# Will this change to a Trainium2 kernel pass its check?

The kernel runs 3 model parts in a row (qwen306, citri, f5) on the 8 cores of one Trainium2 chip. It is written with Tile and Bass and kept as a source tree under src/, which a build step joins into one file. The check builds it, runs it in the instruction-level simulator with the race detector on, and compares the outputs with a reference. The source before the change passes.

## The change

~~~diff
--- a/src/citri/conv.py
+++ b/src/citri/conv.py
@@ -17,11 +17,12 @@
     work = stat[:OWN, 8:20].rearrange("p (n s) -> p n s", s=6)
     row_stats(k, stat[:OWN, 0:2], halves, work)
     inv_sqrt(k, stat[:OWN, 2:3], stat[:OWN, 1:2], EPS)
+    filler(1)
     mean, scale, move = stat[:OWN, 0:1], stat[:OWN, 2:3], stat[:OWN, 3:4]
     low, high = halves
     nc.vector.scalar_tensor_tensor(move, mean, -1.0, scale, ALU.mult, ALU.mult)
     nc.vector.tensor_scalar(z[:, :384], low, mean, scale, ALU.subtract, ALU.mult)
     nc.scalar.activation(z[:, 384:], high, ACT.Identity, bias=move, scale=scale)
     features(k, B_HT, z, ht, lambda t: k.vec.col(name("g_a", b), t), lambda t: k.vec.col(name("b_a", b), t), "ht")
-    filler(1)
+    filler(2)
 
--- a/src/citri/entry.py
+++ b/src/citri/entry.py
@@ -42,13 +42,11 @@
     gone = sent(k)
     x.receive(0)
     f_mod.add_one(k)
-    q_ffn.rest(k, last_ones, range(3, 9))
-    f_rows.prepare(k)
-    q_ffn.rest(k, last_ones, range(9, 24))
+    f_rows.columns(k)
+    q_ffn.rest(k, last_ones, range(3, 20))
     x.close()
     before, after = neighbours(k, flat, 0)
     nc.vector.tensor_copy(xt[:, :, :HALO], before)
     nc.vector.tensor_copy(xt[:, :, HALO + OWN : WIDE], after)
-    q_ffn.end(k, last_ones)
-    k.stream.fill(2, gone)
+    return last_ones, gone
 
--- a/src/common/stream.py
+++ b/src/common/stream.py
@@ -2,7 +2,7 @@
 from src.common.types import BF16, P, row_bytes
 SLOT = 8192
 RUN = 1024
-SLOTS, EXTRA = 12, (4, 1, 1)
+SLOTS, EXTRA = 12, (4, 2)
 def plan(p, first, grown, shrunk, last):
     p.add("ring", [P, SLOT // 2], BF16, first, last, copies=SLOTS)
     for i, stages in enumerate(zip(grown, shrunk)):
--- a/src/f5/config.py
+++ b/src/f5/config.py
@@ -10,7 +10,7 @@
 COLS = ("core_a", "core_b", "hbm")
 SHARDS = {f"f5_{w}": (None, COLS) for w in ("w_q", "w_k", "w_v", "w_mod")} | {f"f5_{b}": (COLS,) for b in ("b_q", "b_k", "b_v", "b_mod")}
 WIDE = 3 * HEADS * HEAD
-B_MOD, B_SUM, B_ROWS, B_WIDE, B_TRIG, B_FOLD = 7, (3, 4), 2, (3, 4), (3, 4), (0, 1)
+B_MOD, B_SUM, B_ROWS, B_WIDE, B_TRIG, B_FOLD = 7, (3, 4), 2, (3, 4), (3, 4), (1, 2)
 B_QKV, B_SPREAD, B_TURN, B_VT, B_Y1 = (0, 1, 2), 6, (3, 4), 5, 7
 B_S, B_TOP, B_ST, B_PV, B_MIX = ((0, 1, 5, 7), (0, 1, 6, 0)), 7, (3, 4, 5, 2), (0, 1), 6
 B_PROJ, B_PAIR, B_H2, B_UP, B_HT, B_DOWN = (0, 1), 3, (2, 5), (4, 6), (3, 5), (0, 1)
--- a/src/f5/plan.py
+++ b/src/f5/plan.py
@@ -57,10 +57,11 @@
 DOWNS = (0, 2, 1, 3)
 def mod_loads():
     return [Load(f"f.mod{i}", "f5_w_mod", (512 * i, 512 * i + 512), (0, 768)) for i in range(2)]
+def qkv_loads():
+    return [Load("f.wqkv", parts=[Part(f"f5_w_{w}", (0, WIDTH), (0, 128), 128 * i) for i, w in enumerate("qkv")])]
 def loads():
     rows = (0, WIDTH)
-    out = [Load("f.wqkv", parts=[Part(f"f5_w_{w}", rows, (0, 128), 128 * i) for i, w in enumerate("qkv")])]
-    out += [Load(f"f.wo{i}", "f5_w_o", (512 * i, 512 * i + 512), rows) for i in range(2)]
+    out = [Load(f"f.wo{i}", "f5_w_o", (512 * i, 512 * i + 512), rows) for i in range(2)]
     out += [Load(f"f.up{i}", "f5_w_up", (256 * i, 256 * i + 256), (0, HIDDEN)) for i in range(4)]
     out += [Load(f"f.down{i}", "f5_w_down", (512 * i, 512 * i + 512), rows) for i in DOWNS]
     return out
--- a/src/f5/rows.py
+++ b/src/f5/rows.py
@@ -3,14 +3,18 @@
 from src.f5.config import B_ROWS, B_WIDE, HALF, KT, OWN
 from src.f5.mod import vector
 NAMES = ("gate2", "bias2", "gate5", "bias5")
-def prepare(k):
+def columns(k):
     nc, cols = k.nc, k.sb("f.cols")
     for i, (m, bias) in enumerate(((2, "f5_b_o"), (5, "f5_b_down"))):
         nc.vector.tensor_copy(cols[:, 16 * i : 16 * i + 8], vector(k, m))
         nc.vector.tensor_tensor(cols[:, 16 * i + 8 : 16 * i + 16], vector(k, m), k.vec.col(bias, 0, KT), ALU.mult)
-    ps, rows = k.bank(B_ROWS, [32, P], F32, "rows"), k.sb("f.rows")
-    nc.tensor.transpose(ps[:], cols[:], k.consts.ident32[:])
-    nc.gpsimd.memset(rows[:], 0.0)
+    k.nc.gpsimd.memset(k.sb("f.rows")[:], 0.0)
+def turn(k):
+    ps = k.bank(B_ROWS, [32, P], F32, "rows")
+    k.nc.tensor.transpose(ps[:], k.sb("f.cols")[:], k.consts.ident32[:])
+    return ps
+def split(k, ps):
+    nc, rows = k.nc, k.sb("f.rows")
     nc.vector.tensor_copy(rows[:32, 0, :], ps[:])
     nc.vector.tensor_tensor(rows[:32, 1, :], ps[:], rows[:32, 0, :], ALU.subtract)
 def pick(k, v):
--- a/src/qwen306/ffn.py
+++ b/src/qwen306/ffn.py
@@ -55,7 +55,6 @@
         for name in (f"q.{w}{j}{half}" for w in ("gate", "up") for half in range(2)):
             k.stream.done(name)
         k.stream.eager = False
-    k.stream.fill(3)
 def feed(k, ps, n, a, b):
     w = k.stream.take(f"q.down{n // 4}")[:, n % 4, a:b]
     return k.nc.tensor.matmul(ps[:], lhsT=k.sb("q.hidt", n // 4)[:, n % 4, :], rhs=w, start=n == 0, stop=n == 4 * BLOCKS - 1)
--- a/src/qwen306/pipeline.py
+++ b/src/qwen306/pipeline.py
@@ -18,12 +18,12 @@
     qkv.leave(k, 0, ps)
     boot.turn_rows(k)
     qkv.scales(k, 0)
-    qkv.turn_x(k, 2, B_XT[2])
+    k.stream.fill(SLOTS, qkv.turn_x(k, 2, B_XT[2]))
     ps = qkv.project(k, 1, B_EARLY[2])
     boot.turn_columns(k)
     qkv.row_square(k, 1)
     qkv.leave(k, 1, ps)
-    k.stream.fill(SLOTS, qkv.turn_x(k, 3, B_XT[0]))
+    qkv.turn_x(k, 3, B_XT[0])
     ps = qkv.project(k, 2, B_EARLY[0])
     qkv.rope(k, 0)
     qkv.scales(k, 1)
@@ -83,10 +83,9 @@
             step(k, j)
             if j == 1:
                 k.stream.grow(0)
-                k.stream.fill(3)
+                k.stream.fill(4)
             if j == 3:
                 k.stream.grow(1)
-                k.stream.grow(2)
                 proj.send_early(k, x)
         attn.turn_mix(k, TILES - 1)
         proj.send_late(k, x)
--- a/src/schedule.py
+++ b/src/schedule.py
@@ -42,7 +42,7 @@
     first, last = STAGES[0], STAGES[-1]
     consts.plan(p, first, last)
     vectors.plan(p, sheets, first, last)
-    stream.plan(p, first, ("q_attn", "q_late", "q_late"), ("q_ffn", "q_ffn", "c_1"), last)
+    stream.plan(p, first, ("q_attn", "q_late"), ("q_ffn", "q_ffn"), last)
     warm.plan(p, first, last)
     q_plan.buffers(p)
     c_plan.buffers(p)
@@ -56,7 +56,7 @@
         k.arena = Arena(make_plan(sheets), sbuf, psum)
         k.vec = vectors.Vectors(k, sheets)
         q, c = q_plan.loads(), [(c_plan.ups(b), c_plan.downs(b)) for b in range(2)]
-        loads = q[:4] + f_plan.mod_loads() + q[4:] + sum(c[0], []) + sum(c[1], []) + f_plan.loads()
+        loads = q[:4] + f_plan.mod_loads() + q[4:] + sum(c[0], []) + f_plan.qkv_loads() + sum(c[1], []) + f_plan.loads()
         k.stream = stream.Stream(k, loads)
         boot(k)
         f5(k, citri(k, qwen(k)))
@@ -96,26 +96,32 @@
     return x
 def citri(k, x):
     with k.tc.manual_schedule(engines={ENG.PE, ENG.Activation, ENG.DVE, ENG.Pool}):
-        c_entry.enter(k, x)
+        last_ones, gone = c_entry.enter(k, x)
         banks, wide = c_conv.open_banks(k), []
         c_conv.convolve(k, 0, banks, k.sb("c.xt"))
         for b in range(2):
             x = c_squeeze.open_exchange(k, b, [] if b else [q_out.arrivals(k)])
             c_squeeze.half_scale(k, b)
-            def filler(late):
-                if late == b == 0:
-                    wide.extend(f_rows.pick(k, v) for v in range(2))
-                    f_rows.leave(k, 0, wide[0])
-                    warm.hold(k, c_config.B_HT[0], 3)
-                elif b == 0:
-                    f_rows.leave(k, 1, wide[1])
-                elif not late:
-                    wide.append(f_rows.pick(k, 3))
-                    f_rows.leave(k, 3, wide[3])
-                    warm.hold(k, c_config.B_HT[0], 4)
-                else:
-                    f_fold.clear(k)
-                    c_squeeze.residual(k, gate, y)
+            def filler(step):
+                if step == 0 and b == 0:
+                    wide.append(f_rows.turn(k))
+                    q_ffn.rest(k, last_ones, range(20, 24))
+                    warm.hold(k, c_config.B_HT[1], 6)
+                elif step == 0:
+                    f_rows.leave(k, 2, f_rows.pick(k, 2))
+                    warm.hold(k, c_config.B_HT[0], 5)
+                elif step == 1 and b == 0:
+                    f_rows.split(k, wide[0])
+                    f_rows.leave(k, 0, f_rows.pick(k, 0))
+                elif step == 2:
+                    f_rows.leave(k, 2 * b + 1, f_rows.pick(k, 2 * b + 1))
+                    if b == 0:
+                        q_ffn.end(k, last_ones)
+                        k.stream.fill(4, gone)
+                    else:
+                        f_fold.clear(k)
+                        c_squeeze.residual(k, gate, y)
+                        f_fold.weights(k)
             c_conv.norm(k, b, banks, filler)
             if b == 0:
                 q_out.send(k, x)
@@ -126,16 +132,11 @@
             if b == 0:
                 moves, banks = f_fold.moves(k) + biases.moves(k, "f.bup", [("f5_b_up", 0)]), c_conv.open_banks(k)
                 c_conv.convolve(k, 1, banks, k.sb("c.xt"), last=False)
-                k.stream.fill(3, gone)
+                k.stream.fill(5, gone)
                 stream.burst(k, "small2", moves)
-                k.stream.fill(1)
-                wide.append(f_rows.pick(k, 2))
-                f_rows.leave(k, 2, wide[2])
+                warm.hold(k, c_config.B_HOLD, 3)
             else:
-                k.stream.shrink(2)
-                f_fold.weights(k)
-                f_fold.corrections(k)
-                f_fold.tables(k)
+                warm.hold(k, c_config.B_HOLD, 10)
             x.close()
             c_squeeze.pool(k, b)
             gate = c_squeeze.gate(k, b)
@@ -148,10 +149,12 @@
             c_squeeze.final(k, gate, y, tiles)
             f_entry.send(k, x, part)
         f_entry.note(k, x)
-        warm.hold(k, f_config.B_VT, 10)
         k.stream.fill(6, sent(k))
         c_out.share(k, x)
         f_qkv.preset(k)
+        f_fold.corrections(k)
+        f_fold.tables(k)
+        warm.hold(k, f_config.B_VT, 4)
     return x
 def f5(k, x):
     with k.tc.manual_schedule(engines={ENG.PE, ENG.Activation, ENG.DVE, ENG.SP, ENG.Pool}):
~~~

## Review

The diff moves q_ffn.rest, q_ffn.end, the f_rows steps and the stream fills, and changes B_FOLD and the ring extras. Starting from the hunks of src/schedule.py: in what order do the stages run before the change, and in which of them do the ring extras grow and shrink?

~~~text
$ cat -n src/schedule.py | sed -n '32,111p'
32	def make_sheets():
33	    one, two = vectors.Sheet("one", "q_proj"), vectors.Sheet("two", "q_proj")
34	    for b, sheet in enumerate((one, two)):
35	        for what, n in c_config.VECTORS:
36	            sheet.add(c_config.name(what, b), n)
37	    for v, n in f_config.VECTORS:
38	        two.add(v, n)
39	    return [one, two]
40	def make_plan(sheets):
41	    p = Plan(STAGES)
42	    first, last = STAGES[0], STAGES[-1]
43	    consts.plan(p, first, last)
44	    vectors.plan(p, sheets, first, last)
45	    stream.plan(p, first, ("q_attn", "q_late", "q_late"), ("q_ffn", "q_ffn", "c_1"), last)
46	    warm.plan(p, first, last)
47	    q_plan.buffers(p)
48	    c_plan.buffers(p)
49	    f_plan.buffers(p)
50	    p.pack()
51	    return p
52	def run(tc, ins, outs):
53	    k = Ctx(tc, ins, outs)
54	    k.sheets = sheets = make_sheets()
55	    with tc.sbuf_pool(name="arena", bufs=1) as sbuf, tc.psum_pool(name="banks", bufs=1) as psum:
56	        k.arena = Arena(make_plan(sheets), sbuf, psum)
57	        k.vec = vectors.Vectors(k, sheets)
58	        q, c = q_plan.loads(), [(c_plan.ups(b), c_plan.downs(b)) for b in range(2)]
59	        loads = q[:4] + f_plan.mod_loads() + q[4:] + sum(c[0], []) + sum(c[1], []) + f_plan.loads()
60	        k.stream = stream.Stream(k, loads)
61	        boot(k)
62	        f5(k, citri(k, qwen(k)))
63	def boot(k):
64	    with k.tc.manual_schedule(engines={ENG.SP, ENG.Pool, ENG.DVE}):
65	        warm.start(k)
66	        k.consts = consts.Consts(k)
67	        q_boot.load_gains(k)
68	        q_boot.load_x(k, range(1))
69	        q_boot.load_weights(k)
70	        q_boot.load_x(k, range(1, 2))
71	        q_boot.load_tables(k)
72	        q_boot.load_x(k, range(2, q_config.TILES))
73	        for j in range(q_config.TILES):
74	            k.nc.gpsimd.memset(k.sb("q.qkv", j)[:, 512:513], 1.0)
75	        for i, s in enumerate(k.sheets):
76	            k.vec.clear(s)
77	            stream.burst(k, s.name, k.vec.moves(s), slot=15 + i)
78	        k.pid_sync, k.pid_scalar = k.nc.sync.partition_id(), k.nc.scalar.partition_id()
79	        q_boot.load_own(k, k.pid_sync)
80	        k.pid_vector = k.nc.vector.partition_id()
81	def qwen(k):
82	    gone = q_pipeline.run(k)
83	    stream.burst(k, "small", c_entry.small_moves(k, 0) + c_entry.small_moves(k, 1), after=gone)
84	    x = c_entry.open_exchange(k)
85	    f_mod.send(k, x)
86	    with k.tc.manual_schedule(engines={ENG.PE, ENG.Activation, ENG.DVE}):
87	        q_proj.project(k, 0)
88	        q_proj.project(k, 1, lambda: q_proj.turn(k, 0))
89	        banks = q_ffn.open_banks(k)
90	        q_ffn.begin(k, banks, range(6))
91	        q_proj.turn(k, 1)
92	        q_ffn.begin(k, banks, range(6, 8))
93	        q_proj.scale(k)
94	        q_proj.done(k)
95	        q_ffn.run(k, banks, lambda j: c_entry.make_taps(k, j // 3, j % 3), [k.sb(f"vec.{s.name}") for s in k.sheets])
96	    return x
97	def citri(k, x):
98	    with k.tc.manual_schedule(engines={ENG.PE, ENG.Activation, ENG.DVE, ENG.Pool}):
99	        c_entry.enter(k, x)
100	        banks, wide = c_conv.open_banks(k), []
101	        c_conv.convolve(k, 0, banks, k.sb("c.xt"))
102	        for b in range(2):
103	            x = c_squeeze.open_exchange(k, b, [] if b else [q_out.arrivals(k)])
104	            c_squeeze.half_scale(k, b)
105	            def filler(late):
106	                if late == b == 0:
107	                    wide.extend(f_rows.pick(k, v) for v in range(2))
108	                    f_rows.leave(k, 0, wide[0])
109	                    warm.hold(k, c_config.B_HT[0], 3)
110	                elif b == 0:
111	                    f_rows.leave(k, 1, wide[1])
~~~

Those lines show boot, qwen, citri and f5 in order and the ring extras growing in q_attn and q_late, shrinking in q_ffn and c_1; the later fillers lay past the shown lines. The diff sets EXTRA to (4, 2) in src/common/stream.py and moves several fills. How do fill, take, done, grow and shrink pick and free a slot?

~~~text
$ cat -n src/common/stream.py | sed -n '1,80p'
1	from src.common.order import wait_for
2	from src.common.types import BF16, P, row_bytes
3	SLOT = 8192
4	RUN = 1024
5	SLOTS, EXTRA = 12, (4, 1, 1)
6	def plan(p, first, grown, shrunk, last):
7	    p.add("ring", [P, SLOT // 2], BF16, first, last, copies=SLOTS)
8	    for i, stages in enumerate(zip(grown, shrunk)):
9	        p.add(f"ring.{i}", [P, SLOT // 2], BF16, *stages, copies=EXTRA[i])
10	def place_of(slot):
11	    if slot < SLOTS:
12	        return "ring", slot
13	    slot -= SLOTS
14	    for step, n in enumerate(EXTRA):
15	        if slot < n:
16	            return f"ring.{step}", slot
17	        slot -= n
18	class Part:
19	    def __init__(self, source, rows, cols, at=0):
20	        self.source, self.rows, self.cols, self.at = source, rows, cols, at
21	def split(source, rows, cols):
22	    cuts = [*range(cols[0], cols[1], RUN), cols[1]]
23	    return [Part(source, rows, (a, b), a - cols[0]) for a, b in zip(cuts, cuts[1:])]
24	class Load:
25	    def __init__(self, name, source=None, rows=None, cols=None, parts=None):
26	        self.name, self.parts = name, parts or split(source, rows, cols)
27	        rows = self.parts[0].rows
28	        self.shape = [P, (rows[1] - rows[0]) // P, sum(p.cols[1] - p.cols[0] for p in self.parts)]
29	        assert row_bytes(self.shape, BF16) <= SLOT, name
30	    def moves(self, tile, ins):
31	        for p in self.parts:
32	            (r0, r1), (c0, c1) = p.rows, p.cols
33	            yield tile[:, :, p.at : p.at + c1 - c0], ins[p.source][r0:r1, c0:c1].rearrange("(k p) c -> p k c", p=P)
34	class Stream:
35	    def __init__(self, k, loads):
36	        self.k, self.loads, self.next, self.freed, self.eager = k, loads, 0, set(), True
37	        self.free, self.usable, self.retired = list(range(SLOTS)), SLOTS, set()
38	        self.tiles, self.slots = {}, {}
39	        self.sems = [k.tc.alloc_semaphore(f"ring{i}") for i in range(SLOTS + sum(EXTRA))]
40	    def fill(self, count, after=None):
41	        while count and self.free and self.next < len(self.loads):
42	            load, slot = self.loads[self.next], self.free.pop(0)
43	            t = self.k.arena.fresh(*place_of(slot), load.shape)
44	            with self.k.tc.tile_critical(name=f"load_{load.name}", done={(self.sems[slot], 16 * len(load.parts)): [t]}) as section:
45	                for dst, src in load.moves(t, self.k.ins):
46	                    self.k.nc.sync.dma_start(dst, src).then_inc(self.sems[slot], 16)
47	            if after is not None:
48	                wait_for(self.k, section, after, "the wires carry an exchange until then")
49	                after = None
50	            self.tiles[load.name], self.slots[load.name] = t, slot
51	            self.next += 1
52	            count -= 1
53	    def take(self, name):
54	        return self.tiles[name]
55	    def done(self, name):
56	        assert name in self.tiles and name not in self.freed, name
57	        self.freed.add(name)
58	        if self.slots[name] not in self.retired:
59	            self.free.append(self.slots[name])
60	        if self.eager:
61	            self.fill(1)
62	    def grow(self, step):
63	        first = self.usable
64	        self.usable += EXTRA[step]
65	        self.free += range(first, self.usable)
66	    def shrink(self, step):
67	        first = SLOTS + sum(EXTRA[:step])
68	        self.retired |= set(range(first, first + EXTRA[step]))
69	        self.free = [s for s in self.free if s not in self.retired]
70	def burst(k, name, moves, engine=None, after=None, slot=None):
71	    tiles = []
72	    if slot is None and "late" not in k.bursts:
73	        k.bursts["late"] = k.tc.alloc_semaphore("burst")
74	    sem = k.bursts["late"] if slot is None else k.stream.sems[slot]
75	    for t, _, _ in moves:
76	        if not any(t is u for u in tiles):
77	            tiles.append(t)
78	    with k.tc.tile_critical(name=f"burst_{name}", done={(sem, 16 * len(moves)): tiles}) as section:
79	        for _, dst, src in moves:
80	            (engine or k.nc.sync).dma_start(dst, src).then_inc(sem, 16)
~~~

Those lines show that free slots leave from the front of a list, grow appends extras, shrink retires them, and done refills while eager. Hazards so far: extra slots that the new plan ends at q_ffn, and reordered loads. The diff drops a fill in src/qwen306/ffn.py: when are extras shrunk and q.down blocks read?

~~~text
$ cat -n src/qwen306/ffn.py | sed -n '1,80p'
1	from src.common.line import Line
2	from src.common.types import ACT, ALU, BF16, F32, P
3	from src.qwen306.config import B_DOWN, B_GATE, B_HID, B_UP, KT, PARTS
4	BLOCKS = 6
5	class Steps:
6	    def __init__(self):
7	        self.gate, self.up, self.act, self.hid, self.turn, self.copy = ([0] * BLOCKS for _ in range(6))
8	        self.fill = 0
9	def before(steps, j):
10	    return steps[j] if j >= 0 else 0
11	def open_banks(k):
12	    return [[k.bank(bank, [P, 512], F32, name) for bank in banks] for name, banks in (("gate", B_GATE), ("up", B_UP))]
13	def begin(k, banks, steps):
14	    for n in steps:
15	        name, i = ("gate", "up")[n // 4], n % 4
16	        w = k.stream.take(f"q.{name}00")[:, i, :512]
17	        k.nc.tensor.matmul(banks[n // 4][0][:], lhsT=k.sb("q.h2t")[:, i, :], rhs=w, start=i == 0, stop=False)
18	def run(k, banks, filler, read):
19	    nc, s, done = k.nc, Steps(), {}
20	    pe, act, dve = Line(k, "pe", nc.tensor), Line(k, "act", nc.scalar), Line(k, "dve", nc.vector)
21	    (gate, up), x1, y0 = banks, k.sb("q.x1"), k.sb("q.y0")
22	    turned = [k.bank(B_HID[j], [P, 4, P], BF16, "hidt") for j in range(2)]
23	    sums = [k.bank(B_DOWN[n], [P, b - a], F32, "down") for n, (a, b) in enumerate(PARTS[:2])]
24	    with k.tc.tile_critical(name="ffn", done=done):
25	        for j in range(BLOCKS):
26	            project(k, j, s, pe, act, dve, gate[j % 2], up[j % 2])
27	            if j:
28	                turn(k, j - 1, s, pe, act, dve, turned[(j - 1) % 2])
29	            written, last = filler(j)
30	            s.fill = dve.step(last)
31	            done.setdefault(dve.at(s.fill), []).extend(written)
32	        for n, (a, b) in enumerate(PARTS[:2]):
33	            for block in range(BLOCKS):
34	                if n == 0 and block == 2:
35	                    turn(k, BLOCKS - 1, s, pe, act, dve, turned[(BLOCKS - 1) % 2])
36	                if n == 0:
37	                    pe.until(act, s.copy[block])
38	                for i in range(4):
39	                    last = feed(k, sums[n], 4 * block + i, a, b)
40	            at = pe.step(last)
41	            dve.until(pe, at)
42	            out = dve.step(nc.vector.tensor_tensor(y0[:, a:b], sums[n][:], x1[:, a:b], ALU.add))
43	        for j in range(BLOCKS // 2):
44	            done.setdefault(pe.at(s.up[2 * j + 1]), []).extend(weights(k, j))
45	        for j in range(BLOCKS):
46	            done.setdefault(act.at(s.copy[j]), []).append(k.sb("q.hidt", j))
47	        done.setdefault(pe.at(s.turn[-1]), []).extend([k.sb("q.h2t"), k.sb("q.hid", 0), k.sb("q.hid", 1)])
48	        done.setdefault(act.at(s.copy[-1]), []).extend(gate + turned)
49	        done.setdefault(dve.at(s.fill), []).extend(up + [k.sb("q.act", 0), k.sb("q.act", 1), k.sb("q.stat2"), k.consts.ident] + read)
50	        done.setdefault(pe.at(at), []).extend([k.sb("q.hidt", j) for j in range(BLOCKS)] + [k.stream.take(f"q.down{j}") for j in range(BLOCKS)])
51	        done.setdefault(dve.at(out), []).extend(sums + [x1, y0])
52	    k.stream.shrink(0)
53	    k.stream.shrink(1)
54	    for j in range(BLOCKS // 2):
55	        for name in (f"q.{w}{j}{half}" for w in ("gate", "up") for half in range(2)):
56	            k.stream.done(name)
57	        k.stream.eager = False
58	    k.stream.fill(3)
59	def feed(k, ps, n, a, b):
60	    w = k.stream.take(f"q.down{n // 4}")[:, n % 4, a:b]
61	    return k.nc.tensor.matmul(ps[:], lhsT=k.sb("q.hidt", n // 4)[:, n % 4, :], rhs=w, start=n == 0, stop=n == 4 * BLOCKS - 1)
62	def open_rest(k):
63	    return k.bank(B_DOWN[2], [P, PARTS[2][1] - PARTS[2][0]], F32, "rest")
64	def rest(k, ps, steps):
65	    for n in steps:
66	        feed(k, ps, n, *PARTS[2])
67	def end(k, ps):
68	    a, b = PARTS[2]
69	    k.nc.vector.tensor_tensor(k.sb("q.y0")[:, a:b], ps[:], k.sb("q.x1")[:, a:b], ALU.add)
70	    for j in range(BLOCKS):
71	        k.stream.done(f"q.down{j}")
72	def weights(k, j):
73	    return [k.stream.take(f"q.{w}{j}{half}") for w in ("gate", "up") for half in range(2)]
74	def project(k, j, s, pe, act, dve, gate, up):
75	    nc, h, scale = k.nc, k.sb("q.h2t"), k.sb("q.stat2")[:, 3:4]
76	    a, hid = k.sb("q.act", j % 2), k.sb("q.hid", j % 2)
77	    col = slice(512 * (j % 2), 512 * (j % 2) + 512)
78	    pe.until(dve, before(s.hid, j - 2))
79	    for ps, name, steps in ((gate, f"q.gate{j // 2}", s.gate), (up, f"q.up{j // 2}", s.up)):
80	        for i in range(0 if j else KT // 2, KT):
~~~

The rest sum opens in bank B_DOWN[2], and end reads it; extras are shrunk after the ffn block. With the change, the last steps of rest run after turn, and end runs after the first pick and leave, so a bank shared with the sum would be a hazard. Starting from these names: which bank numbers do B_DOWN, B_ROWS, B_WIDE, B_HT and B_HOLD hold?

~~~text
$ grep -rnE '\bB_[A-Z0-9_]+\b.* = |^(TILES|PARTS|KT|SLOTS)\b|\bB_HOLD\b|def (bank|hold|wait_for)\(' src
src/citri/squeeze.py:1:from src.citri.config import B_HOLD, B_SE, HALO, KT, OWN, SQUEEZE, TOKENS, WIDE, name
src/citri/squeeze.py:36:    ps, cols = k.bank(B_HOLD, [P, 8], F32, "ex"), [slice(t * P, (t + 1) * P) for t in range(KT)]
src/citri/config.py:5:KT, HT = WIDTH // 128, HIDDEN // 128
src/citri/config.py:7:B_XT, B_U, B_HT, B_HID, B_Y, B_SE, B_HOLD = 7, (0, 1), (2, 6), (3, 4, 0, 1), (5, 7), 6, 2
src/qwen306/config.py:3:TILES, KT = TOKENS // 128, WIDTH // 128
src/qwen306/config.py:8:B_S, B_ST, B_PV, B_QKV, B_TURN = 0, (2, 3, 4), 5, 6, 7
src/qwen306/config.py:9:B_XT, B_EARLY = (2, 3, 4), (6, 0, 1)
src/qwen306/config.py:10:B_PROJ, B_H2, B_GATE, B_UP, B_HID, B_DOWN = (6, 7), (4, 5), (0, 2), (1, 3), (4, 5), (6, 7, 3)
src/qwen306/config.py:11:PARTS = ((0, 512), (512, 768), (768, 1024))
src/common/warm.py:10:def hold(k, bank, count):
src/common/ctx.py:9:    def bank(self, first, shape, dtype, name="ps"):
src/common/arena.py:76:    def bank(self, first, shape, dtype, name):
src/common/stream.py:5:SLOTS, EXTRA = 12, (4, 1, 1)
src/common/order.py:3:def wait_for(k, later, earlier, reason):
src/f5/config.py:3:TILES, KT, HT, KIN = TOKENS // 128, WIDTH // 128, HIDDEN // 128, 6
src/f5/config.py:6:PARTS = [(0, 4), (4, 6)]
src/f5/config.py:13:B_MOD, B_SUM, B_ROWS, B_WIDE, B_TRIG, B_FOLD = 7, (3, 4), 2, (3, 4), (3, 4), (0, 1)
src/f5/config.py:14:B_QKV, B_SPREAD, B_TURN, B_VT, B_Y1 = (0, 1, 2), 6, (3, 4), 5, 7
src/f5/config.py:15:B_S, B_TOP, B_ST, B_PV, B_MIX = ((0, 1, 5, 7), (0, 1, 6, 0)), 7, (3, 4, 5, 2), (0, 1), 6
src/f5/config.py:16:B_PROJ, B_PAIR, B_H2, B_UP, B_HT, B_DOWN = (0, 1), 3, (2, 5), (4, 6), (3, 5), (0, 1)
~~~

The grep shows B_DOWN ending in bank 3, B_WIDE = (3, 4), B_ROWS = 2, citri B_HT = (2, 6) and B_HOLD = 2. In the change the sum of rest is read by end in step 2 of the filler, after pick(k, 0) in step 1. From the f_rows calls of the diff: which B_WIDE bank does pick take for each v?

~~~text
$ cat -n src/f5/rows.py | sed -n '1,50p'
1	from src.common.matmul import accumulate
2	from src.common.types import ACT, ALU, F32, P
3	from src.f5.config import B_ROWS, B_WIDE, HALF, KT, OWN
4	from src.f5.mod import vector
5	NAMES = ("gate2", "bias2", "gate5", "bias5")
6	def prepare(k):
7	    nc, cols = k.nc, k.sb("f.cols")
8	    for i, (m, bias) in enumerate(((2, "f5_b_o"), (5, "f5_b_down"))):
9	        nc.vector.tensor_copy(cols[:, 16 * i : 16 * i + 8], vector(k, m))
10	        nc.vector.tensor_tensor(cols[:, 16 * i + 8 : 16 * i + 16], vector(k, m), k.vec.col(bias, 0, KT), ALU.mult)
11	    ps, rows = k.bank(B_ROWS, [32, P], F32, "rows"), k.sb("f.rows")
12	    nc.tensor.transpose(ps[:], cols[:], k.consts.ident32[:])
13	    nc.gpsimd.memset(rows[:], 0.0)
14	    nc.vector.tensor_copy(rows[:32, 0, :], ps[:])
15	    nc.vector.tensor_tensor(rows[:32, 1, :], ps[:], rows[:32, 0, :], ALU.subtract)
16	def pick(k, v):
17	    ps = k.bank(B_WIDE[v % len(B_WIDE)], [P, HALF], F32, "wide")
18	    for t in range(KT):
19	        pick = k.consts.ident[:, 8 * v + t : 8 * v + t + 1].to_broadcast([P, OWN])
20	        s, col = t // 4, slice(t % 4 * P, t % 4 * P + P)
21	        accumulate(k.nc, ps[OWN * s : OWN * s + OWN, col], [(pick, k.sb("f.rows")[:, i, :]) for i in range(2)])
22	    return ps
23	def leave(k, v, ps):
24	    k.nc.scalar.activation(k.sb(f"f.{NAMES[v]}")[:], ps[:], ACT.Copy)
~~~

The grep pointed to bank at line 76 of src/common/arena.py, and line 17 of src/f5/rows.py shows the bank that pick takes. Following fresh from src/common/stream.py and bank from src/qwen306/ffn.py: where does taking a bank or slot again place the new tile?

~~~text
$ cat -n src/common/arena.py | sed -n '24,95p'
24	        items = list(self.buffers.values())
25	        span, floor = lambda b: b.last - b.first, self.floor()
26	        full = self.stages[max(floor, key=floor.get)]
27	        orders = [
28	            lambda b: (-span(b), b.first, -b.total),
29	            lambda b: (-b.total, b.first),
30	            lambda b: (-b.total * (span(b) + 1), b.first),
31	            lambda b: (b.first, -span(b), -b.total),
32	            lambda b: (-b.last, -b.total, b.first),
33	            lambda b: (-(b.first <= full <= b.last), -span(b), -b.total),
34	            lambda b: (-(b.first <= full <= b.last), -b.total, -span(b)),
35	        ]
36	        best = min((self.fit(sorted(items, key=o)) for o in orders), key=lambda m: m[0])
37	        for seed in range(100):
38	            if best[0] <= SBUF_LIMIT:
39	                break
40	            luck = random.Random(seed)
41	            weight = {b.name: b.total * (span(b) + 1) * luck.uniform(0.3, 1) for b in items}
42	            best = min(best, self.fit(sorted(items, key=lambda b: -weight[b.name])), key=lambda m: m[0])
43	        assert best[0] <= SBUF_LIMIT, f"{best[0]} bytes of a partition; live at once: {self.floor()}"
44	        for b in items:
45	            b.offset = best[1][b.name]
46	        return best[0]
47	    def fit(self, items):
48	        at, placed = {}, []
49	        for b in items:
50	            live = sorted((at[o.name], at[o.name] + o.total) for o in placed if o.first <= b.last and b.first <= o.last)
51	            pos = 0
52	            for lo, hi in live:
53	                if pos + b.total <= lo:
54	                    break
55	                pos = max(pos, hi)
56	            at[b.name] = pos
57	            placed.append(b)
58	        return max(at[b.name] + b.total for b in items), at
59	    def floor(self):
60	        return {s: sum(b.total for b in self.buffers.values() if b.first <= i <= b.last) for s, i in self.stages.items()}
61	class Arena:
62	    def __init__(self, plan, sbuf, psum):
63	        self.plan, self.sbuf, self.psum = plan, sbuf, psum
64	        self.live, self.count = {}, 0
65	    def tile(self, name, copy=0):
66	        if (name, copy) not in self.live:
67	            self.live[name, copy] = self.fresh(name, copy)
68	        return self.live[name, copy]
69	    def fresh(self, name, copy=0, shape=None, dtype=None):
70	        b = self.plan.buffers[name]
71	        self.count += 1
72	        shape, dtype = list(shape or b.shape), dtype or b.dtype
73	        assert row_bytes(shape, dtype) <= b.each, name
74	        label = f"{name}_{copy}_{self.count}".replace(".", "_")
75	        return self.sbuf.tile(shape, dtype, name=label, tag=label, offset=b.offset + (copy % b.copies) * b.each)
76	    def bank(self, first, shape, dtype, name):
77	        self.count += 1
78	        label = f"{name}_{self.count}".replace(".", "_")
79	        assert first * BANK + row_bytes(shape, dtype) <= 8 * BANK and shape[0] <= P, label
80	        return self.psum.tile(list(shape), dtype, name=label, tag=label, offset=first * BANK)
~~~

pick takes bank 3 for v = 0 at rows.py line 17, and arena.py lines 76-80 make a fresh PSUM tile at a fixed offset, so what an older tile there keeps is not shown. Following psum.tile: where does the library decide how a tile placed at a used offset waits on, or invalidates, the older one?

~~~text
$ grep -rnE 'overlap|offset=|stale|def tile\(|released|deadlock|uninit' lib/concourse/tile.py
(library or docs, not printed)
~~~

Reading around the hunk of src/citri/entry.py: where is last_ones made, and what do rest and end precede before the change?

~~~text
$ cat -n src/citri/entry.py | sed -n '20,62p'
20	    return [diag] if third == 2 else [], last
21	def neighbours(k, packs, at):
22	    slot = lambda i: packs[:, bass.ds(k.pid_vector + i, 1), at:].squeeze(1).rearrange("p (k e) -> p k e", e=4)
23	    return slot(0)[:, :, 2:], slot(2)[:, :, :2]
24	def open_exchange(k):
25	    all_edges = k.sb("c.edges")
26	    k.nc.gpsimd.memset(all_edges[:], 0.0)
27	    for wide in ("c.xt", "c.gy"):
28	        k.nc.gpsimd.memset(k.sb(wide)[:, :, WIDE:], 0.0)
29	    return Exchange(k, "edges", [f_mod.arrivals(k), all_edges[:, 1:9].rearrange("p r k e -> p r (k e)")])
30	def enter(k, x):
31	    nc, xt, y0 = k.nc, k.sb("c.xt"), k.sb("q.y0")
32	    edge, all_edges = k.sb("c.edge"), k.sb("c.edges")
33	    warm.table(k, ACT.Gelu_apprx_tanh)
34	    last_ones = q_ffn.open_rest(k)
35	    q_ffn.rest(k, last_ones, range(3))
36	    ps = flip(k, B_XT, [y0[:OWN, i * P : (i + 1) * P] for i in range(KT)], P, "cxt")
37	    nc.vector.tensor_copy(edge[:, :, 0:2], ps[:, :, :HALO])
38	    nc.vector.tensor_copy(edge[:, :, 2:4], ps[:, :, OWN - HALO :])
39	    nc.vector.tensor_copy(xt[:, :, HALO : HALO + OWN], ps[:])
40	    flat = all_edges[:].rearrange("p r k e -> p r (k e)")
41	    x.send(edge[:].rearrange("p k e -> p (k e)"), gather="R p c -> S p R c")
42	    gone = sent(k)
43	    x.receive(0)
44	    f_mod.add_one(k)
45	    q_ffn.rest(k, last_ones, range(3, 9))
46	    f_rows.prepare(k)
47	    q_ffn.rest(k, last_ones, range(9, 24))
48	    x.close()
49	    before, after = neighbours(k, flat, 0)
50	    nc.vector.tensor_copy(xt[:, :, :HALO], before)
51	    nc.vector.tensor_copy(xt[:, :, HALO + OWN : WIDE], after)
52	    q_ffn.end(k, last_ones)
53	    k.stream.fill(2, gone)
~~~

entry.py lines 34-35 open last_ones in bank 3, and line 52 reads it; before, end preceded all pick calls, while the diff puts end after pick(k, 0). The grep of the library pointed to the tile method at line 1581 of lib/concourse/tile.py. Does a tile at a given offset wait for the older tile?

~~~text
$ cat -n lib/concourse/tile.py | sed -n '1581,1660p'
(library or docs, not printed)
~~~

Those lines did not show it: that method makes a single-tile pool and takes no offset. The pool tile with an offset, which src/common/arena.py line 80 uses, must be described elsewhere. From the offset argument: what do the pages say about tiles placed over the same bytes?

~~~text
$ grep -rnE '(offset.*(tile|pool|tag|overlap))|((tile|pool|tag|overlap).*offset)|older tile|earlier tile|displace' docs
(library or docs, not printed)
~~~

The grep pointed to the Tile page, lines 48 to 61: the first write of a tile placed by offset waits on tiles that were written before it on those bytes. The last sum read, end, comes after pick in the changed filler, so what that wait includes decides the kind of failure. From those lines: what happens when the earlier tile is used after the later one's first write?

~~~text
$ cat -n docs/trainium-docs/programming-models/02-tile.md | sed -n '44,70p'
(library or docs, not printed)
~~~

Line 48 of that page has a tile's first write wait for the last use of tiles that were written before it on its bytes, so pick(k, 0) waits for end. Whether that closes a cycle depends on DVE work that is ahead of end and behind pick. From the features call in the conv.py hunk: on which engines does features leave its bank, between steps 1 and 2?

~~~text
$ grep -rnE 'features|\b(g|b|a|c|m|s|gain|gains|bias|shift|scale|offset|add|mul|mult|gamma|beta|move|up|by|to|one|two|plus|times|weight)\((t|i|n|j)\)' src
src/citri/conv.py:3:from src.common.turned import features
src/citri/conv.py:25:    features(k, B_HT, z, ht, lambda t: k.vec.col(name("g_a", b), t), lambda t: k.vec.col(name("b_a", b), t), "ht")
src/common/turned.py:3:def features(k, banks, rows, out, gain, bias, name):
src/common/turned.py:12:                k.nc.scalar.activation(out[:, t, :], ps[:, i, :], ACT.Identity, bias=bias(t), scale=gain(t))
src/common/turned.py:14:                k.nc.vector.tensor_scalar(out[:, t, :], ps[:, i, :], gain(t), bias(t), ALU.mult, ALU.add)
~~~

turned.py lines 12 and 14 show that features leaves its bank through both ScalarE and VectorE; the condition that picks the branch was not shown. So end on VectorE stands behind features, which stands behind pick(k, 0) on TensorE, while pick waits for end. The question for the check: does the build report this cycle of waits?

## Verdict

1. The change leaves the sum last_ones open past citri entry: rest for 20 to 23 moves to filler step 0, end to step 2. It also reorders loads and fills, and alters the ring extras and B_FOLD.
2. open_rest puts the sum in B_DOWN[2] (ffn.py line 63), bank 3 (qwen306/config.py line 10). pick(k, 0) opens B_WIDE[0] (f5/rows.py line 17), bank 3 too (f5/config.py line 13).
3. Before, end (entry.py line 52) read the sum before citri's fillers called pick. Now pick(k, 0) runs in step 1, and end, on VectorE (ffn.py line 69), in step 2.
4. The Tile page, line 48, makes a tile's first write wait for the last use of tiles that were written before it on its bytes. pick on TensorE therefore waits for end.
5. manual_schedule likely keeps program order on each engine. features stands between: its bank is left at turned.py line 14 on VectorE, or line 12 on ScalarE. Its TensorE work likely follows pick, and end follows its VectorE work. leave(k, 0) on ScalarE also precedes the high half of z. The cycle is pick, features, end, pick.
6. Open: the branch condition in turned.py; the load order in the extra slots (ring.1 now ends at q_ffn with two slots); the fills; B_FOLD at banks 1 and 2. These weigh less than the bank 3 cycle, which likely stops the build.

Forecast: deadlock.

## The check

~~~text
tile_stack_qwen306_citri_f5.py: 46 modules, 1844 lines
E   concourse.bass_interp.DeadlockException: Deadlock detected!
E   Tile ring_6_284_2326 (needed by I-4777, InstRemoteWaitInc from src/common/stream.py:44) is waiting for a slot of tag 'ring_6_284' (without tag= or offset=, a tile's tag is its name) of pool 'arena' (bufs=1); live tiles on the bytes of that tag's free slots: ring_6_235_1711.
E   Tile ring_7_337_2808 (needed by I-4809, InstRemoteWaitInc from src/common/stream.py:44) is waiting for a slot of tag 'ring_7_337' (without tag= or offset=, a tile's tag is its name) of pool 'arena' (bufs=1); live tiles on the bytes of that tag's free slots: ring_7_236_1717.
E   Tile ring_8_338_2813 (needed by I-4814, InstRemoteWaitInc from src/common/stream.py:44) is waiting for a slot of tag 'ring_8_338' (without tag= or offset=, a tile's tag is its name) of pool 'arena' (bufs=1); live tiles on the bytes of that tag's free slots: ring_8_237_1723.
E   Tile ring_9_339_2818 (needed by I-4819, InstRemoteWaitInc from src/common/stream.py:44) is waiting for a slot of tag 'ring_9_339' (without tag= or offset=, a tile's tag is its name) of pool 'arena' (bufs=1); live tiles on the bytes of that tag's free slots: ring_9_238_1729.
E   Tile ring_10_340_2824 (needed by I-4824, InstRemoteWaitInc from src/common/stream.py:44) is waiting for a slot of tag 'ring_10_340' (without tag= or offset=, a tile's tag is its name) of pool 'arena' (bufs=1); live tiles on the bytes of that tag's free slots: ring_10_260_1903.
E   Tile ring_11_341_2830 (needed by I-4829, InstRemoteWaitInc from src/common/stream.py:44) is waiting for a slot of tag 'ring_11_341' (without tag= or offset=, a tile's tag is its name) of pool 'arena' (bufs=1); live tiles on the bytes of that tag's free slots: ring_11_261_1908.
E   Tile ring_1_342_2836 (needed by I-4834, InstRemoteWaitInc from src/common/stream.py:44) is waiting for a slot of tag 'ring_1_342' (without tag= or offset=, a tile's tag is its name) of pool 'arena' (bufs=1); live tiles on the bytes of that tag's free slots: ring_1_263_1920.
E   Tile wide_254_1847 (needed by I-1848, InstMatmult from src/common/matmul.py:4) is waiting for a slot of tag 'wide_254' (without tag= or offset=, a tile's tag is its name) of pool 'banks' (bufs=1); live tiles on the bytes of that tag's free slots: rest_240_1739.
E   If tiles on the same bytes must be live at the same time, give one of them other bytes, for example with offset= or a larger ring window.
Core 0 deadlocked waiting for tile slot ring_6_284_2326 (space=SB, bytes=786432, tag=Some("ring_6_284_arena_95")) in I-4777
Core 0 deadlocked waiting for tile slot ring_7_337_2808 (space=SB, bytes=1048576, tag=Some("ring_7_337_arena_95")) in I-4809
Core 0 deadlocked waiting for tile slot ring_8_338_2813 (space=SB, bytes=1048576, tag=Some("ring_8_338_arena_95")) in I-4814
Core 0 deadlocked waiting for tile slot ring_9_339_2818 (space=SB, bytes=1048576, tag=Some("ring_9_339_arena_95")) in I-4819
Core 0 deadlocked waiting for tile slot ring_10_340_2824 (space=SB, bytes=1048576, tag=Some("ring_10_340_arena_95")) in I-4824
Core 0 deadlocked waiting for tile slot ring_11_341_2830 (space=SB, bytes=1048576, tag=Some("ring_11_341_arena_95")) in I-4829
Core 0 deadlocked waiting for tile slot ring_1_342_2836 (space=SB, bytes=1048576, tag=Some("ring_1_342_arena_95")) in I-4834
Core 0 deadlocked waiting for tile slot wide_254_1847 (space=PSUM, bytes=262144, tag=Some("wide_254_banks_98")) in I-1848
(cores stuck: [0]; every core's waits and its program are in check.log)
1 failed
~~~

## Finding the cause

The output names the wide tile waiting for the bank of the live rest tile, as the verdict said. A different bank for the first pick would cure that, if nothing live holds it there. Following B_WIDE, B_SUM, B_TRIG and bank users: which lines of src/ open a bank?

~~~text
$ grep -rnE 'bank\(|B_WIDE|B_SUM|B_TRIG|B_FOLD' src
src/citri/squeeze.py:31:    ps = k.bank(B_SE, [P, 8], F32, "se")
src/citri/squeeze.py:36:    ps, cols = k.bank(B_HOLD, [P, 8], F32, "ex"), [slice(t * P, (t + 1) * P) for t in range(KT)]
src/citri/mlp.py:19:        out.append(k.bank(bank, [P, KT // 2, OWN], F32, "y"))
src/citri/conv.py:6:    return [k.bank(bank, [P, 3, P], F32, "u") for bank in B_U]
src/qwen306/boot.py:28:    ps = k.bank(B_EARLY[1], [P, 512], F32, "gains")
src/qwen306/boot.py:47:    ps = k.bank(B_EARLY[2], [P, 8, P], BF16, "trig")
src/qwen306/boot.py:54:    ps = k.bank(B_EARLY[1], [P, TILES, P], BF16, "trig2")
src/qwen306/proj.py:17:        ps = k.bank(B_GATE[n], [P, 512], F32, "gm")
src/qwen306/proj.py:22:    ps, col = k.bank(B_PROJ[n], [P, 512], F32, "wo"), slice(512 * n, 512 * n + 512)
src/qwen306/attn.py:8:    ps = k.bank(B_S + h if one else B_S, [P, 512 if one else 1024], F32, "s")
src/qwen306/attn.py:17:def next_bank(k):
src/qwen306/attn.py:23:    ps = k.bank(next_bank(k), [P, n, HEADS, P], F32, "st")
src/qwen306/attn.py:33:    ps = k.bank(B_PV, [P, HEADS, HEAD + 1], F32, "pv")
src/qwen306/attn.py:43:    ps = k.bank(B_TURN, [P, HEADS, P], k.sb("q.mixrow").dtype, "mixt")
src/qwen306/ffn.py:12:    return [[k.bank(bank, [P, 512], F32, name) for bank in banks] for name, banks in (("gate", B_GATE), ("up", B_UP))]
src/qwen306/ffn.py:22:    turned = [k.bank(B_HID[j], [P, 4, P], BF16, "hidt") for j in range(2)]
src/qwen306/ffn.py:23:    sums = [k.bank(B_DOWN[n], [P, b - a], F32, "down") for n, (a, b) in enumerate(PARTS[:2])]
src/qwen306/ffn.py:62:    return k.bank(B_DOWN[2], [P, PARTS[2][1] - PARTS[2][0]], F32, "rest")
src/qwen306/qkv.py:14:    ps = k.bank(bank, [P, 512], F32, "qkv")
src/qwen306/pipeline.py:75:        qkv.turn_x(k, j + AHEAD + 2, attn.next_bank(k))
src/common/warm.py:12:    ps = k.bank(bank, [P, WIDE], F32, "warm")
src/common/ctx.py:9:    def bank(self, first, shape, dtype, name="ps"):
src/common/ctx.py:10:        return self.arena.bank(first, shape, dtype, name)
src/common/arena.py:76:    def bank(self, first, shape, dtype, name):
src/common/vectors.py:32:        ps = k.bank(bank, [P, P], BF16, "vec")
src/common/thin.py:5:    sums = [k.bank(b, list(o.shape), F32, name) for b, o in zip(banks, outs)]
src/common/matmul.py:7:    ps = k.bank(bank, [width, len(blocks), p], BF16, name)
src/common/norms.py:18:    s1 = k.bank(banks[0], [p, n], F32, "sum")
src/common/norms.py:22:    s2 = k.bank(banks[1], [n, 1], F32, "square")
src/common/norms.py:27:    spread = k.bank(banks[0], [p, n], F32, "spread")
src/f5/proj.py:24:        ps = k.bank(B_PROJ[n], [P, b - a], F32, "att")
src/f5/proj.py:39:    ps = k.bank(B_PAIR, [P, 2], F32, "pair")
src/f5/config.py:13:B_MOD, B_SUM, B_ROWS, B_WIDE, B_TRIG, B_FOLD = 7, (3, 4), 2, (3, 4), (3, 4), (1, 2)
src/f5/attn.py:8:    ps = k.bank(B_S[h][j], [P, TOKENS], F32, "fs")
src/f5/attn.py:13:    row = k.bank(B_TOP, [HEAD + 1, TOKENS], F32, "top")
src/f5/attn.py:20:        ps = k.bank(B_ST[i], [P, TOKENS], F32, "fst")
src/f5/attn.py:25:    ps = k.bank(B_PV[(2 * h + pair) % len(B_PV)], [P, 2, HEAD + 1], F32, "fpv")
src/f5/rows.py:3:from src.f5.config import B_ROWS, B_WIDE, HALF, KT, OWN
src/f5/rows.py:13:    ps = k.bank(B_ROWS, [32, P], F32, "rows")
src/f5/rows.py:21:    ps = k.bank(B_WIDE[v % len(B_WIDE)], [P, HALF], F32, "wide")
(53 lines in all)
~~~

The bank list above still has to be set against the order of calls. Reading src/citri/conv.py, whose norm holds the filler steps: which engines run what between steps 0, 1 and 2?

~~~text
$ cat -n src/citri/conv.py | sed -n '1,60p'
1	from src.citri.config import B_HT, B_U, EPS, KT, OWN, TAPS, name
2	from src.common.norms import inv_sqrt, row_stats
3	from src.common.turned import features
4	from src.common.types import ACT, ALU, F32, P
5	def open_banks(k):
6	    return [k.bank(bank, [P, 3, P], F32, "u") for bank in B_U]
7	def convolve(k, b, banks, wide, first=True, last=True):
8	    diag = k.sb(f"c.diag{b}")
9	    for t in (0, 3, 1, 4, 2, 5):
10	        for j in range(TAPS):
11	            start, stop = first and t % 3 == 0 and j == 0, last and t % 3 == 2 and j == TAPS - 1
12	            k.nc.tensor.matmul(banks[t // 3][:, t % 3, :], lhsT=wide[:, t, j : j + P], rhs=diag[:, j * KT + t, :], start=start, stop=stop)
13	def norm(k, b, banks, filler):
14	    halves = [ps[:OWN].rearrange("p a c -> p (a c)") for ps in banks]
15	    filler(0)
16	    nc, z, ht, stat = k.nc, k.sb(f"c.z{b}"), k.sb(f"c.ht{b}"), k.sb(f"c.stat{b}")
17	    work = stat[:OWN, 8:20].rearrange("p (n s) -> p n s", s=6)
18	    row_stats(k, stat[:OWN, 0:2], halves, work)
19	    inv_sqrt(k, stat[:OWN, 2:3], stat[:OWN, 1:2], EPS)
20	    filler(1)
21	    mean, scale, move = stat[:OWN, 0:1], stat[:OWN, 2:3], stat[:OWN, 3:4]
22	    low, high = halves
23	    nc.vector.scalar_tensor_tensor(move, mean, -1.0, scale, ALU.mult, ALU.mult)
24	    nc.vector.tensor_scalar(z[:, :384], low, mean, scale, ALU.subtract, ALU.mult)
25	    nc.scalar.activation(z[:, 384:], high, ACT.Identity, bias=move, scale=scale)
26	    features(k, B_HT, z, ht, lambda t: k.vec.col(name("g_a", b), t), lambda t: k.vec.col(name("b_a", b), t), "ht")
27	    filler(2)
~~~

conv.py shows the place of the steps inside norm. The changed src/schedule.py is now in place, so its citri function can be read whole: in what order do pick, leave, end and fill stand for both blocks?

~~~text
$ cat -n src/schedule.py | sed -n '97,175p'
97	def citri(k, x):
98	    with k.tc.manual_schedule(engines={ENG.PE, ENG.Activation, ENG.DVE, ENG.Pool}):
99	        last_ones, gone = c_entry.enter(k, x)
100	        banks, wide = c_conv.open_banks(k), []
101	        c_conv.convolve(k, 0, banks, k.sb("c.xt"))
102	        for b in range(2):
103	            x = c_squeeze.open_exchange(k, b, [] if b else [q_out.arrivals(k)])
104	            c_squeeze.half_scale(k, b)
105	            def filler(step):
106	                if step == 0 and b == 0:
107	                    wide.append(f_rows.turn(k))
108	                    q_ffn.rest(k, last_ones, range(20, 24))
109	                    warm.hold(k, c_config.B_HT[1], 6)
110	                elif step == 0:
111	                    f_rows.leave(k, 2, f_rows.pick(k, 2))
112	                    warm.hold(k, c_config.B_HT[0], 5)
113	                elif step == 1 and b == 0:
114	                    f_rows.split(k, wide[0])
115	                    f_rows.leave(k, 0, f_rows.pick(k, 0))
116	                elif step == 2:
117	                    f_rows.leave(k, 2 * b + 1, f_rows.pick(k, 2 * b + 1))
118	                    if b == 0:
119	                        q_ffn.end(k, last_ones)
120	                        k.stream.fill(4, gone)
121	                    else:
122	                        f_fold.clear(k)
123	                        c_squeeze.residual(k, gate, y)
124	                        f_fold.weights(k)
125	            c_conv.norm(k, b, banks, filler)
126	            if b == 0:
127	                q_out.send(k, x)
128	            c_mlp.up(k, b)
129	            next_y = c_mlp.down(k, b, lambda half, ps: c_squeeze.sums(k, b, half, ps))
130	            c_squeeze.send(k, b, x)
131	            gone, y = sent(k), next_y
132	            if b == 0:
133	                moves, banks = f_fold.moves(k) + biases.moves(k, "f.bup", [("f5_b_up", 0)]), c_conv.open_banks(k)
134	                c_conv.convolve(k, 1, banks, k.sb("c.xt"), last=False)
135	                k.stream.fill(5, gone)
136	                stream.burst(k, "small2", moves)
137	                warm.hold(k, c_config.B_HOLD, 3)
138	            else:
139	                warm.hold(k, c_config.B_HOLD, 10)
140	            x.close()
141	            c_squeeze.pool(k, b)
142	            gate = c_squeeze.gate(k, b)
143	            if b == 0:
144	                c_squeeze.between(k, gate, y)
145	                c_conv.convolve(k, 1, banks, k.sb("c.gy"), first=False)
146	        k.nc.scalar.preload_act_table_set("natural_log_exp_and_others")
147	        x = f_entry.open_exchange(k)
148	        for part, tiles in enumerate(f_config.PARTS):
149	            c_squeeze.final(k, gate, y, tiles)
150	            f_entry.send(k, x, part)
151	        f_entry.note(k, x)
152	        k.stream.fill(6, sent(k))
153	        c_out.share(k, x)
154	        f_qkv.preset(k)
155	        f_fold.corrections(k)
156	        f_fold.tables(k)
157	        warm.hold(k, f_config.B_VT, 4)
158	    return x
159	def f5(k, x):
160	    with k.tc.manual_schedule(engines={ENG.PE, ENG.Activation, ENG.DVE, ENG.SP, ENG.Pool}):
161	        banks = f_qkv.open_banks(k)
162	        f_qkv.run(k, x, banks)
163	        x.close()
164	        c_out.store(k)
165	        f_proj.spread_own(k)
166	        x = f_attn.open_exchange(k)
167	        f_attn.run(k, lambda: f_qkv.scale_v(k, banks), lambda: f_qkv.turn_v(k))
168	        f_attn.send(k, x)
169	        warm.table(k, ACT.Gelu_apprx_tanh)
170	        f_proj.take_own(k)
171	        warm.hold(k, f_config.B_MOD, 8)
172	        k.stream.fill(stream.SLOTS, sent(k))
173	        x.close()
174	    with k.tc.manual_schedule(engines={ENG.PE, ENG.Activation, ENG.DVE, ENG.Pool}):
175	        x = f_out.open_exchange(k)
~~~

In schedule.py lines 115-119 both picks of the first block precede end, in banks 3 and 4, and features in conv.py line 26 stands between pick(k, 0) and end. The buffers that end reads and the rows steps use must also outlive their new place. From these names: until which stage are q.x1, q.y0, f.cols and f.rows planned?

~~~text
$ grep -rnE '"(q\.x1|q\.y0|q\.hidt|f\.cols|f\.rows|c\.z|c\.ht|c\.stat|f\.gate|f\.bias|f\.fold)|STAGES = |B_(TRIG|SUM|WIDE|FOLD)\b|^STAGES|hidt|\("f\.rows' src
src/citri/squeeze.py:23:    k.nc.vector.tensor_scalar(k.sb(f"c.stat{b}")[:, 20:26], k.vec.col(name("ls", b), 0, KT), 0.5, None, ALU.mult)
src/citri/squeeze.py:29:    nc, pool, stat = k.nc, k.sb(f"c.pool{b}"), k.sb(f"c.stat{b}")
src/citri/mlp.py:8:    ht, weights = k.sb(f"c.ht{b}"), [k.stream.take(f"c.up{b}{i}") for i in range(3)]
src/citri/plan.py:11:        p.add(f"c.z{b}", [OWN, WIDTH], BF16, s)
src/citri/plan.py:12:        p.add(f"c.stat{b}", [P, 32], F32, s, "c_1")
src/citri/plan.py:13:        p.add(f"c.ht{b}", [P, KT, OWN], BF16, s)
src/citri/conv.py:16:    nc, z, ht, stat = k.nc, k.sb(f"c.z{b}"), k.sb(f"c.ht{b}"), k.sb(f"c.stat{b}")
src/citri/entry.py:31:    nc, xt, y0 = k.nc, k.sb("c.xt"), k.sb("q.y0")
src/schedule.py:31:STAGES = ("q_boot", "q_attn", "q_late", "q_proj", "q_ffn", "c_0", "c_1", "f_in", "f_attn", "f_proj", "f_ffn", "f_out")
src/qwen306/proj.py:21:    nc, every, x1, xg, stat = k.nc, k.sb("q.mixall"), k.sb("q.x1"), k.sb("q.xg"), k.sb("q.stat2")
src/qwen306/plan.py:31:    p.add("q.x1", [P, WIDTH], F32, "q_proj", "c_0")
src/qwen306/plan.py:39:    p.add("q.hidt", [P, 4, P], BF16, "q_ffn", "c_0", copies=6)
src/qwen306/plan.py:40:    p.add("q.y0", [P, WIDTH], BF16, "q_ffn", "f_ffn")
src/qwen306/plan.py:41:    p.add("q.y0all", [P, 7, WIDTH], BF16, "c_0", "f_ffn")
src/qwen306/ffn.py:21:    (gate, up), x1, y0 = banks, k.sb("q.x1"), k.sb("q.y0")
src/qwen306/ffn.py:22:    turned = [k.bank(B_HID[j], [P, 4, P], BF16, "hidt") for j in range(2)]
src/qwen306/ffn.py:46:            done.setdefault(act.at(s.copy[j]), []).append(k.sb("q.hidt", j))
src/qwen306/ffn.py:50:        done.setdefault(pe.at(at), []).extend([k.sb("q.hidt", j) for j in range(BLOCKS)] + [k.stream.take(f"q.down{j}") for j in range(BLOCKS)])
src/qwen306/ffn.py:60:    return k.nc.tensor.matmul(ps[:], lhsT=k.sb("q.hidt", n // 4)[:, n % 4, :], rhs=w, start=n == 0, stop=n == 4 * BLOCKS - 1)
src/qwen306/ffn.py:68:    k.nc.vector.tensor_tensor(k.sb("q.y0")[:, a:b], ps[:], k.sb("q.x1")[:, a:b], ALU.add)
src/qwen306/ffn.py:96:    s.copy[j] = act.step(nc.scalar.activation(k.sb("q.hidt", j)[:], ps[:], ACT.Copy))
src/qwen306/out.py:4:    return k.sb("q.y0all")[:]
src/qwen306/out.py:6:    every, y0 = k.sb("q.y0all"), k.sb("q.y0")
src/qwen306/out.py:9:    every, y0 = k.sb("q.y0all"), k.sb("q.y0")
src/f5/proj.py:20:    k.nc.vector.tensor_tensor(k.sb("f.x")[:], k.sb("f.own")[:, :HALF], k.sb("f.bias2")[:], ALU.add)
src/f5/proj.py:28:        nc.vector.tensor_tensor(x1[:, a:b], ps[:], k.sb("f.gate2")[:, a:b], ALU.mult)
src/f5/proj.py:64:    nc.vector.tensor_tensor(x1[:], x1[:], k.sb("f.bias5")[:], ALU.add)
src/f5/config.py:13:B_MOD, B_SUM, B_ROWS, B_WIDE, B_TRIG, B_FOLD = 7, (3, 4), 2, (3, 4), (3, 4), (1, 2)
src/f5/rows.py:3:from src.f5.config import B_ROWS, B_WIDE, HALF, KT, OWN
src/f5/rows.py:7:    nc, cols = k.nc, k.sb("f.cols")
src/f5/rows.py:11:    k.nc.gpsimd.memset(k.sb("f.rows")[:], 0.0)
src/f5/rows.py:14:    k.nc.tensor.transpose(ps[:], k.sb("f.cols")[:], k.consts.ident32[:])
src/f5/rows.py:17:    nc, rows = k.nc, k.sb("f.rows")
src/f5/rows.py:21:    ps = k.bank(B_WIDE[v % len(B_WIDE)], [P, HALF], F32, "wide")
src/f5/rows.py:25:        accumulate(k.nc, ps[OWN * s : OWN * s + OWN, col], [(pick, k.sb("f.rows")[:, i, :]) for i in range(2)])
src/f5/plan.py:20:    p.add("f.cols", [P, 32], F32, "q_ffn", "c_0")
src/f5/plan.py:21:    p.add("f.rows", [P, 2, P], BF16, "q_ffn", "c_1")
src/f5/plan.py:53:    p.add("f.hidt", [P, 4, P], BF16, "f_ffn", copies=2)
src/f5/fold.py:3:from src.f5.config import B_FOLD, B_TRIG, HEAD, HEADS, KIN, KT, ORDER, TILES, TOKENS, WIDE
src/f5/fold.py:23:        ps = k.bank(B_TRIG[i], [P, TOKENS], F32, "trig")
(48 lines in all)
~~~

Following the wide_254 tile of the message: which instructions does check.log show waiting on the one that needs it?

~~~text
$ grep -rnE 'wide_25|rest_240|waiting|blocked|Engine|engine' check.log
3:Core 0, ins I-1849, InstMatmult from src/common/matmul.py:4 deadlocked waiting for instruction I-1848, InstMatmult from src/common/matmul.py:4 to start in instruction I-1849
4:Core 0, ins I-1850, InstMatmult from src/common/matmul.py:4 deadlocked waiting for instruction I-1849, InstMatmult from src/common/matmul.py:4 to start in instruction I-1850
5:Core 0, ins I-1851, InstMatmult from src/common/matmul.py:4 deadlocked waiting for instruction I-1849, InstMatmult from src/common/matmul.py:4 to start in instruction I-1851
6:Core 0, ins I-1851, InstMatmult from src/common/matmul.py:4 deadlocked waiting for instruction I-1850, InstMatmult from src/common/matmul.py:4 to start in instruction I-1851
7:Core 0, ins I-1852, InstMatmult from src/common/matmul.py:4 deadlocked waiting for instruction I-1849, InstMatmult from src/common/matmul.py:4 to start in instruction I-1852
8:Core 0, ins I-1852, InstMatmult from src/common/matmul.py:4 deadlocked waiting for instruction I-1851, InstMatmult from src/common/matmul.py:4 to start in instruction I-1852
9:Core 0, ins I-1853, InstMatmult from src/common/matmul.py:4 deadlocked waiting for instruction I-1849, InstMatmult from src/common/matmul.py:4 to start in instruction I-1853
10:Core 0, ins I-1853, InstMatmult from src/common/matmul.py:4 deadlocked waiting for instruction I-1852, InstMatmult from src/common/matmul.py:4 to start in instruction I-1853
11:Core 0, ins I-1853, InstMatmult from src/common/matmul.py:4 deadlocked waiting for instruction I-1851, InstMatmult from src/common/matmul.py:4 to start in instruction I-1853
12:Core 0, ins I-1854, InstMatmult from src/common/matmul.py:4 deadlocked waiting for instruction I-1849, InstMatmult from src/common/matmul.py:4 to start in instruction I-1854
13:Core 0, ins I-1854, InstMatmult from src/common/matmul.py:4 deadlocked waiting for instruction I-1851, InstMatmult from src/common/matmul.py:4 to start in instruction I-1854
14:Core 0, ins I-1854, InstMatmult from src/common/matmul.py:4 deadlocked waiting for instruction I-1853, InstMatmult from src/common/matmul.py:4 to start in instruction I-1854
15:Core 0, ins I-1855, InstMatmult from src/common/matmul.py:4 deadlocked waiting for instruction I-1854, InstMatmult from src/common/matmul.py:4 to start in instruction I-1855
16:Core 0, ins I-1855, InstMatmult from src/common/matmul.py:4 deadlocked waiting for instruction I-1849, InstMatmult from src/common/matmul.py:4 to start in instruction I-1855
17:Core 0, ins I-1855, InstMatmult from src/common/matmul.py:4 deadlocked waiting for instruction I-1851, InstMatmult from src/common/matmul.py:4 to start in instruction I-1855
18:Core 0, ins I-1855, InstMatmult from src/common/matmul.py:4 deadlocked waiting for instruction I-1853, InstMatmult from src/common/matmul.py:4 to start in instruction I-1855
[cut]
~~~

The plan keeps q.x1 and f.cols to c_0, f.rows to c_1 and q.y0 to f_ffn; check.log shows only TensorE products standing behind I-1848, in the lines listed. Before the bank tuple is changed, its readers matter: where in src/ are B_WIDE and the citri banks B_HID used?

~~~text
$ grep -rnE 'B_WIDE|B_SUM|B_HID\b' src
src/citri/config.py:7:B_XT, B_U, B_HT, B_HID, B_Y, B_SE, B_HOLD = 7, (0, 1), (2, 6), (3, 4, 0, 1), (5, 7), 6, 2
src/citri/mlp.py:1:from src.citri.config import B_HID, B_Y, HT, KT, OWN
src/citri/mlp.py:6:GROUP = HT // len(B_HID)
src/citri/mlp.py:12:    outs = [k.sb(f"c.hid{b}", g) for g in range(len(B_HID))]
src/citri/mlp.py:13:    thin.layer(k, f"c_up{b}", B_HID, outs, pairs, ACT.Gelu_apprx_tanh, [ht, k.sb(f"c.bup{b}"), k.consts.ones, *weights])
src/qwen306/config.py:10:B_PROJ, B_H2, B_GATE, B_UP, B_HID, B_DOWN = (6, 7), (4, 5), (0, 2), (1, 3), (4, 5), (6, 7, 3)
src/qwen306/ffn.py:3:from src.qwen306.config import B_DOWN, B_GATE, B_HID, B_UP, KT, PARTS
src/qwen306/ffn.py:22:    turned = [k.bank(B_HID[j], [P, 4, P], BF16, "hidt") for j in range(2)]
src/f5/config.py:13:B_MOD, B_SUM, B_ROWS, B_WIDE, B_TRIG, B_FOLD = 7, (3, 4), 2, (3, 4), (3, 4), (1, 2)
src/f5/rows.py:3:from src.f5.config import B_ROWS, B_WIDE, HALF, KT, OWN
src/f5/rows.py:21:    ps = k.bank(B_WIDE[v % len(B_WIDE)], [P, HALF], F32, "wide")
src/f5/entry.py:6:from src.f5.config import B_MOD, B_SUM, EPS, KIN, ORDER, PARTS, WIDTH
src/f5/entry.py:19:    s1 = k.bank(B_SUM[0], [P, n], F32, "sum")
src/f5/entry.py:28:    s2 = k.bank(B_SUM[1], [P, n], F32, "square")
~~~

Whether bank 4 is free at the changed picks also depends on the citri hidden banks (3, 4, 0, 1), whose code lies in src/citri/mlp.py as the last grep showed. Reading that file: are the hidden banks left before down ends, and so before the second block's norm?

~~~text
$ cat -n src/citri/mlp.py | sed -n '1,40p'
1	from src.citri.config import B_HID, B_Y, HT, KT, OWN
2	from src.common import thin
3	from src.common.biases import per_feature
4	from src.common.matmul import accumulate
5	from src.common.types import ACT, F32, P
6	GROUP = HT // len(B_HID)
7	def up(k, b):
8	    ht, weights = k.sb(f"c.ht{b}"), [k.stream.take(f"c.up{b}{i}") for i in range(3)]
9	    def pairs(m):
10	        col = slice(m * P, (m + 1) * P)
11	        return [per_feature(k, f"c.bup{b}", col, OWN)] + [(weights[t // 2][:, t % 2, col], ht[:, t, :]) for t in range(KT)]
12	    outs = [k.sb(f"c.hid{b}", g) for g in range(len(B_HID))]
13	    thin.layer(k, f"c_up{b}", B_HID, outs, pairs, ACT.Gelu_apprx_tanh, [ht, k.sb(f"c.bup{b}"), k.consts.ones, *weights])
14	    for i in range(3):
15	        k.stream.done(f"c.up{b}{i}")
16	def down(k, b, each):
17	    hid, out = lambda m: k.sb(f"c.hid{b}", m // GROUP)[:, m % GROUP, :], []
18	    for half, bank in enumerate(B_Y):
19	        out.append(k.bank(bank, [P, KT // 2, OWN], F32, "y"))
20	        for i in range(KT // 2):
21	            col = slice((3 * half + i) * P, (3 * half + i + 1) * P)
22	            pairs = [(k.stream.take(f"c.down{b}{m // 4}")[:, m % 4, col], hid(m)) for m in range(HT)]
23	            accumulate(k.nc, out[half][:, i, :], [per_feature(k, f"c.bdown{b}", col, OWN)] + pairs)
24	        each(half, out[half])
25	    for i in range(3):
26	        k.stream.done(f"c.down{b}{i}")
27	    return out
~~~

rows.py line 21 is the use of B_WIDE in src/, and mlp.py lines 12-27 show that down reads the hidden outputs after the layer on banks 3, 4, 0 and 1. Bank 4 is used by pick(k, 1) already, and it can likely serve each pick in turn. Does the kernel pass with the picks kept off bank 3?

The message names wide_254 waiting for the bank of the live tile rest_240 in I-1848, a matmul. open_rest puts the sum in B_DOWN[2], bank 3, and pick(k, 0) opens B_WIDE[0], also bank 3 (rows.py line 21). The change moved q_ffn.end from citri/entry.py to step 2 of the filler (schedule.py line 119), after pick(k, 0) in step 1 (line 115). pick on TensorE waits for the last use of the sum, end on VectorE. End stands behind features (conv.py line 26), whose bank VectorE reads at turned.py line 14 and whose TensorE work stands behind pick. That closes the cycle; the ring tiles in the message are likely waiting behind it.

~~~diff
--- a/src/f5/config.py
+++ b/src/f5/config.py
@@ -10,7 +10,7 @@
 COLS = ("core_a", "core_b", "hbm")
 SHARDS = {f"f5_{w}": (None, COLS) for w in ("w_q", "w_k", "w_v", "w_mod")} | {f"f5_{b}": (COLS,) for b in ("b_q", "b_k", "b_v", "b_mod")}
 WIDE = 3 * HEADS * HEAD
-B_MOD, B_SUM, B_ROWS, B_WIDE, B_TRIG, B_FOLD = 7, (3, 4), 2, (3, 4), (3, 4), (1, 2)
+B_MOD, B_SUM, B_ROWS, B_WIDE, B_TRIG, B_FOLD = 7, (3, 4), 2, (4,), (3, 4), (1, 2)
 B_QKV, B_SPREAD, B_TURN, B_VT, B_Y1 = (0, 1, 2), 6, (3, 4), 5, 7
 B_S, B_TOP, B_ST, B_PV, B_MIX = ((0, 1, 5, 7), (0, 1, 6, 0)), 7, (3, 4, 5, 2), (0, 1), 6
 B_PROJ, B_PAIR, B_H2, B_UP, B_HT, B_DOWN = (0, 1), 3, (2, 5), (4, 6), (3, 5), (0, 1)
~~~

The build likely no longer stops at the wide tile, since each pick opens bank 4 and the sum keeps bank 3 until end. pick(k, 1) then waits for leave(k, 0), which stands before it on ScalarE. The kernel likely passes; a fault of the moved loads or extra ring slots could still appear.

~~~text
tile_stack_qwen306_citri_f5.py: 46 modules, 1844 lines
Relative error of output 0 in the simulator: 3.091e-03
Relative error of output 1 in the simulator: 3.609e-03
Relative error of output 2 in the simulator: 4.512e-03
1 passed
~~~

## Why

The change moves q_ffn.end to filler step 2 in src/schedule.py, after pick(k, 0) in step 1. The sum tile rest lies in bank 3, B_DOWN[2], and pick opened its wide tile in B_WIDE[0], also bank 3. Tile's scheduler stopped the build with wide_254 waiting for the bytes of the live rest_240. Changing only B_WIDE to (4,), with the rest of the change kept, let the kernel pass, and the ring waits went with it. The path by which end in turn waited for pick, likely through features and its VectorE branch in src/common/turned.py, was not isolated by the runs. Here the build failed with pick(k, 0) written ahead of end in the sum's bank, while the source before the change, with end ahead of the picks, and the version with the picks in bank 4 passed.

Read before the verdict: src/schedule.py:32-111, src/common/stream.py:1-80, src/qwen306/ffn.py:1-80, src/f5/rows.py:1-50, src/common/arena.py:24-95, src/citri/entry.py:20-62, lib/concourse/tile.py:1581-1660, docs/trainium-docs/programming-models/02-tile.md:44-70.
